# Will this change to a Trainium2 kernel pass its check?

The kernel runs 4 model parts in a row (deberta, vae, musicgen, opt350) on the 8 cores of one Trainium2 chip. It is written with Tile and Bass and kept as a source tree under src/, which a build step joins into one file. The check builds it, runs it in the instruction-level simulator with the race detector on, and compares the outputs with a reference. The source before the change passes.

## The change

~~~diff
--- a/src/common/vectors.py
+++ b/src/common/vectors.py
@@ -18,8 +18,9 @@
         if any(e[4] < P for e in self.entries):
             nc.vector.memset(rows[:n_rows, :], 0.0)
         for key, source, skip, n, width, columns in self.entries:
-            src = kit.ins[source][:].flatten()[skip : skip + n * width].rearrange("(n w) -> n w", w=width)
-            for c in columns:
+            pieces = [(source, skip, c) for c in columns] if isinstance(source, str) else source
+            for name, start, c in pieces:
+                src = kit.ins[name][:].flatten()[start : start + n * width].rearrange("(n w) -> n w", w=width)
                 engine.dma_start(out=rows[self.at[key] : self.at[key] + n, c : c + width], in_=src)
         ps = kit.bank(bank, [P, P], BF16, "vec")
         nc.tensor.transpose(ps[:, :n_rows], rows[:n_rows, :], kit.ident[:n_rows, :n_rows])
--- a/src/deberta/attention.py
+++ b/src/deberta/attention.py
@@ -6,10 +6,11 @@
 CHUNKS = ((0, 512), (512, 512), (1024, 256))
 UNITS = [(h, m) for m in range(5) for h in (0, 1)] + [(2, m) for m in range(5)]
 N = len(UNITS)
+PAIRS = [tuple(range(u, min(u + 2, N))) for u in range(0, N, 2)]
 SPLIT = 3
 KINDS = ("s", "cm", "exp", "rc", "nrm", "t0", "t1", "e0", "e1", "pv", "oev")
-def ends(u):
-    return UNITS[u][0] > 0
+def puts(pair):
+    return 1 if UNITS[pair[0]][0] == 0 else len(pair)
 class Pipeline:
     def __init__(self, kit):
         self.kit, self.ev = kit, Events(kit, "da", KINDS)
@@ -18,39 +19,47 @@
         self.high = kit.bank(7, [128, KB - SPLIT, 128], BF16, "high")
         self.neg = [kit.sb("d_neg", copy=i) for i in range(2)]
         self.prob = [kit.sb("d_P", copy=i) for i in range(3)]
-        self.turned = [kit.sb("d_PT", copy=i) for i in range(2)]
+        self.turned = [kit.sb("d_PT", copy=i) for i in range(4)]
         self.st = [kit.sb("d_st", copy=i) for i in range(4)]
         self.send = kit.state["d_send"]
         self.t0 = self.low[:].bitcast(BF16)[:, 0 : 128 * SPLIT].rearrange("p (b c) -> p b c", c=128)
         self.o = self.low[:, 256:384]
     def scores(self, u):
         kit, ev, (h, m) = self.kit, self.ev, UNITS[u]
-        QT, KTt, T = (kit.state[n] for n in ("d_QT", "d_KT", "d_T"))
-        t, rows, ps = h // 2, slice(64 * (h % 2), 64 * (h % 2) + 64), self.score[u % 2]
+        QT, swapped, KTt, T = (kit.state[n] for n in ("d_QT", "d_QT2", "d_KT", "d_T"))
+        ps, queries, t = self.score[u % 2], slice(128 * m, 128 * m + 128), h // 2
+        near = slice(64 * (h % 2), 64 * (h % 2) + 64)
+        far = slice(64 - near.start, 128 - near.start)
         ev.wait(kit.nc.tensor, "cm", u - 1)
-        q, j = QT[rows, t, 128 * m : 128 * m + 128], 1024 - 256 * m
-        for c0, n in CHUNKS:
+        for c, (c0, n) in enumerate(CHUNKS):
+            rows = far if c == 1 else near
+            q = swapped[rows, queries] if c == 1 and h < 2 else QT[rows, t, queries]
             kit.nc.tensor.matmul(ps[:, c0 : c0 + n], q, KTt[rows, t, c0 : c0 + n], start=True, stop=False)
+        j = 1024 - 256 * m
         for c0, n in CHUNKS:
             last = kit.nc.tensor.matmul(ps[:, c0 : c0 + n], kit.anti[:], T[:, h, j + c0 : j + c0 + n], start=False, stop=True)
         ev.mark("s", last)
     def turn(self, u):
         kit, ev = self.kit, self.ev
-        ev.wait(kit.nc.tensor, "nrm", u + 1)
+        put = sum(puts(pair) for pair in PAIRS if pair[-1] <= u - 2)
+        for kind, n in (("nrm", u + 1), ("e0", u), ("e1", u), ("oev", put)):
+            ev.wait(kit.nc.tensor, kind, n)
         for b in range(KB):
             out = self.t0[:, b] if b < SPLIT else self.high[:, b - SPLIT]
             last = kit.nc.tensor.transpose(out, self.prob[u % 3][:, 128 * b : 128 * b + 128], kit.ident[:])
             if b in (SPLIT - 1, KB - 1):
                 ev.mark("t0" if b < SPLIT else "t1", last)
-    def mix(self, u):
-        kit, ev, h = self.kit, self.ev, UNITS[u][0]
-        for kind, n in (("e0", u + 1), ("e1", u + 1), ("oev", sum(ends(i) for i in range(u)))):
+    def mix(self, p):
+        kit, ev, pair = self.kit, self.ev, PAIRS[p]
+        for kind, n in (("e0", pair[-1] + 1), ("e1", pair[-1] + 1), ("oev", sum(map(puts, PAIRS[:p])))):
             ev.wait(kit.nc.tensor, kind, n)
-        out = self.o[64 * (h % 2) : 64 * (h % 2) + 64]
         for b in range(KB):
-            last = kit.nc.tensor.matmul(
-                out, kit.state["d_V"][:, b, 64 * h : 64 * h + 64], self.turned[u % 2][:, b, :], start=b == 0, stop=b == KB - 1
-            )
+            for side, u in enumerate(pair):
+                h = UNITS[u][0]
+                last = kit.nc.tensor.matmul(
+                    self.o[64 * side : 64 * side + 64], kit.state["d_V"][:, b, 64 * h : 64 * h + 64], self.turned[u % 4][:, b, :],
+                    start=b == 0, stop=b == KB - 1,
+                )
         ev.mark("pv", last)
     def keep_warm(self, n):
         for _ in range(n):
@@ -69,17 +78,21 @@
     def move_low(self, u):
         v, ev = self.kit.nc.vector, self.ev
         ev.wait(v, "t0", u + 1)
-        ev.mark("e0", v.tensor_copy(self.turned[u % 2][:, 0:SPLIT, :], self.t0))
-    def put(self, u):
-        v, ev, (h, m) = self.kit.nc.vector, self.ev, UNITS[u]
-        ev.wait(v, "pv", u + 1)
-        t, rows = h // 2, slice(0, 128 if h < 2 else 64)
-        bias = VECS.column(self.kit, "v01" if h < 2 else "v2")
-        if m == 0:
-            out, n = self.send[rows, :, t, 64:80], 16
-        else:
-            out, n = self.send[rows, 2 * m - 2 : 2 * m, t, 0:64], 64
-        ev.mark("oev", v.tensor_scalar_add(out, self.o[rows].rearrange("p (s c) -> p s c", c=n), bias[rows, :]))
+        ev.mark("e0", v.tensor_copy(self.turned[u % 4][:, 0:SPLIT, :], self.t0))
+    def put(self, p):
+        v, ev, pair = self.kit.nc.vector, self.ev, PAIRS[p]
+        ev.wait(v, "pv", p + 1)
+        both = puts(pair) == 1 and len(pair) == 2
+        for side, u in enumerate(pair[:1] if both else pair):
+            h, m = UNITS[u]
+            rows = slice(0, 128) if both else slice(64 * side, 64 * side + 64)
+            to = rows if both else slice(0, 64)
+            bias = VECS.column(self.kit, "v01" if both else "v2")
+            if m == 0:
+                out, n = self.send[to, :, h // 2, 64:80], 16
+            else:
+                out, n = self.send[to, 2 * m - 2 : 2 * m, h // 2, 0:64], 64
+            ev.mark("oev", v.tensor_scalar_add(out, self.o[rows].rearrange("p (s c) -> p s c", c=n), bias[rows, :]))
     def exp(self, u):
         a, ev, st = self.kit.nc.scalar, self.ev, self.st[u % 4]
         ev.wait(a, "cm", u + 1)
@@ -87,23 +100,27 @@
     def move_high(self, u):
         a, ev = self.kit.nc.scalar, self.ev
         ev.wait(a, "t1", u + 1)
-        ev.mark("e1", a.copy(self.turned[u % 2][:, SPLIT:, :], self.high[:]))
+        ev.mark("e1", a.copy(self.turned[u % 4][:, SPLIT:, :], self.high[:]))
     def run(self):
         at = lambda u: 0 <= u < N
+        ending = {pair[-1]: p for p, pair in enumerate(PAIRS)}
         self.scores(0)
         for k in range(N + 3):
-            for f, u in ((self.mix, k - 3), (self.turn, k - 2), (self.scores, k + 1)):
+            p = ending.get(k - 3)
+            if p is not None:
+                self.mix(p)
+            for f, u in ((self.turn, k - 2), (self.scores, k + 1)):
                 at(u) and f(u)
             for f, u in ((self.divide, k - 2), (self.move_scores, k), (self.move_low, k - 2)):
                 at(u) and f(u)
-            at(k - 3) and ends(k - 3) and self.put(k - 3)
-            if k == N + 2:
-                self.keep_warm(26)
+            if p is not None:
+                self.put(p)
             for f, u in ((self.exp, k - 1), (self.move_high, k - 2)):
                 at(u) and f(u)
+        self.keep_warm(26)
     def tiles(self):
         st = self.kit.state
-        inputs = [st["d_QT"], st["d_KT"], st["d_T"], st["d_V"], self.kit.anti, self.kit.ident]
+        inputs = [st["d_QT"], st["d_QT2"], st["d_KT"], st["d_T"], st["d_V"], self.kit.anti, self.kit.ident]
         return {
             "pv": [*inputs, *self.turned, *self.prob], "cm": self.score, "e0": self.turned, "e1": [self.high, *self.turned],
             "exp": [*self.neg, *self.st, *self.prob], "nrm": [*self.prob, *self.st], "rc": self.st,
--- a/src/deberta/load.py
+++ b/src/deberta/load.py
@@ -4,12 +4,8 @@
 from src.deberta.config import H, KB, T_COLS
 from src.deberta.plan import VECS
 def weights(kit, engine, name, buf):
-    w = kit.sb(buf)
-    src = kit.ins[name][:, :].rearrange("(k p) n -> p k n", p=128)
-    engine.dma_start(out=w[:, :, 0:192], in_=src)
-    if w.shape[2] > 192:
-        engine.dma_start(out=w[:, :, 192:256], in_=src[:, :, 128:192])
-    kit.state[buf] = w
+    w = kit.state[buf] = kit.sb(buf)
+    engine.dma_start(out=w[:], in_=kit.ins[name][:, :].rearrange("(p k) n -> p k n", k=6))
 def run(kit):
     nc, ins = kit.nc, kit.ins
     x = ins["deberta_x"]
--- a/src/deberta/plan.py
+++ b/src/deberta/plan.py
@@ -5,6 +5,7 @@
 VECS = Pack("d_vecs", "d_load", "d_out", [
     ("q01", "deberta_b_q", 0, 1, 128, (0,)), ("q2", "deberta_b_q", 128, 1, 64, (0, 64)),
     ("k01", "deberta_b_k", 0, 1, 128, (0,)), ("k2", "deberta_b_k", 128, 1, 64, (0, 64)),
+    ("k10", (("deberta_b_k", 64, 0), ("deberta_b_k", 0, 64)), 0, 1, 64, ()),
     ("v01", "deberta_b_v", 0, 1, 128, (0,)), ("v2", "deberta_b_v", 128, 1, 64, (0, 64)),
     whole("o", "deberta_b_o", KT), whole("g_a", "deberta_g_a", KT), whole("b_a", "deberta_b_a", KT),
     whole("up", "deberta_b_up", FT), whole("down", "deberta_b_down", KT), whole("g_m", "deberta_g_m", KT), whole("b_m", "deberta_b_m", KT),
@@ -13,8 +14,10 @@
     return VECS.bufs() + [
         Buf("d_xn", (D,), BF16, "d_load", "d_qkv", copies=KB),
         Buf("d_xT", (KT, S), BF16, "d_load", "d_qkv"),
-        Buf("d_wq", (KT, 256), BF16, "d_load", "d_qkv"),
-        Buf("d_wk", (KT, 256), BF16, "d_load", "d_qkv"),
+        Buf("d_wq", (KT, 192), BF16, "d_load", "d_qkv"),
+        Buf("d_wk", (KT, 192), BF16, "d_load", "d_qkv"),
+        Buf("d_w2", (KT, 128), BF16, "d_load", "d_qkv", copies=2),
+        Buf("d_QT2", (640,), BF16, "d_qkv", "d_attn"),
         Buf("d_wv", (KT, 192), BF16, "d_load", "d_qkv"),
         Buf("d_T", (H, T_COLS), BF16, "d_load", "d_attn"),
         Buf("d_xo", (2, D), BF16, "d_load", "d_attn"),
@@ -24,7 +27,7 @@
         Buf("d_V", (KB, 192), BF16, "d_qkv", "d_attn"),
         Buf("d_P", (S,), BF16, "d_attn", "d_attn", copies=3),
         Buf("d_neg", (S,), F32, "d_attn", "d_attn", copies=2),
-        Buf("d_PT", (KB, 128), BF16, "d_attn", "d_attn", copies=2),
+        Buf("d_PT", (KB, 128), BF16, "d_attn", "d_attn", copies=4),
         Buf("d_st", (4,), F32, "d_attn", "d_attn", copies=4),
         Buf("d_send", (8, 2, 80), BF16, "d_attn", "d_mix"),
         Buf("d_recv", (8, 2, 80), BF16, "d_attn", "d_mix"),
--- a/src/deberta/qkv.py
+++ b/src/deberta/qkv.py
@@ -1,48 +1,86 @@
+from concourse import mybir
 from src.common.kit import ALU, BF16, ds
 from src.common.matmul import accumulate
-from src.deberta.config import KB, KT, S
+from src.deberta.config import D, KB, KT
 from src.deberta.plan import VECS
-def transpose_x(kit):
-    nc = kit.nc
-    xT = kit.sb("d_xT")
-    for b in range(KB):
-        ps = kit.bank(b % 4, [128, KT, 128], BF16, "xT")
+class Projections:
+    def __init__(self, kit):
+        self.kit, self.nc, st = kit, kit.nc, kit.state
+        self.wq, self.wk, self.wv = st["d_wq"], st["d_wk"], st["d_wv"]
+        self.xT, self.QT, self.QT2, self.KT, self.V = (kit.sb(n) for n in ("d_xT", "d_QT", "d_QT2", "d_KT", "d_V"))
+        st.update(d_QT=self.QT, d_QT2=self.QT2, d_KT=self.KT, d_V=self.V)
+        self.turns = 0
+    def pairs_of_heads(self):
+        self.wk10, self.wq22 = (self.kit.sb("d_w2", copy=i) for i in range(2))
+        for at, src in ((0, 64), (64, 0)):
+            self.nc.gpsimd.tensor_copy(self.wk10[:, :, at : at + 64], self.wk[:, :, src : src + 64])
+            self.nc.gpsimd.tensor_copy(self.wq22[:, :, at : at + 64], self.wq[:, :, 128:192])
+    def turn(self, blocks):
+        for b in blocks:
+            ps = self.kit.bank(self.turns % 2, [128, KT, 128], BF16, "xT")
+            for k in range(KT):
+                self.nc.tensor.transpose(ps[:, k, :], self.kit.state["d_xn"][b][:, k:D:KT], self.kit.ident[:])
+            copy = self.nc.scalar.copy if b % 2 else self.nc.vector.tensor_copy
+            copy(self.xT[:, :, 128 * b : 128 * b + 128], ps[:])
+            self.turns += 1
+    def keys(self, c0, n, w, bias, bank):
+        ps = self.kit.bank(bank, [128, n], name="k")
+        accumulate(self.nc, ps[:], ((w[:, k, 0:128], self.xT[:, k, c0 : c0 + n]) for k in range(KT)))
+        self.nc.scalar.add(self.KT[:, 0, c0 : c0 + n], ps[:], VECS.column(self.kit, bias))
+    def keys_third(self, bank):
+        w = self.wk[:, :, 128:192]
+        ps = [self.kit.bank(bank + i, [128, 512], name="k2") for i in range(2)]
         for k in range(KT):
-            nc.tensor.transpose(ps[:, k, :], kit.state["d_xn"][b][:, 128 * k : 128 * k + 128], kit.ident[:])
-        copy = nc.scalar.copy if b % 2 else nc.vector.tensor_copy
-        copy(xT[:, :, 128 * b : 128 * b + 128], ps[:])
-    kit.state["d_xT"] = xT
+            for i in range(2):
+                out = ps[i][64 * i : 64 * i + 64, :]
+                self.nc.tensor.matmul(out, w[:, k, :], self.xT[:, k, 512 * i : 512 * i + 512], start=k == 0, stop=k == KT - 1)
+        bias = VECS.column(self.kit, "k2")
+        for i in range(2):
+            rows = slice(64 * i, 64 * i + 64)
+            self.nc.scalar.add(self.KT[rows, 1, 512 * i : 512 * i + 512], ps[i][rows, :], bias[rows, :])
+        ps = self.kit.bank(bank, [128, 256], name="k2")
+        accumulate(self.nc, ps[0:64, :], ((w[:, k, :], self.xT[:, k, 1024:1280]) for k in range(KT)))
+        self.nc.scalar.add(self.KT[0:64, 1, 1024:1280], ps[0:64, :], bias[0:64, :])
+    def queries(self, t, w, bias, banks):
+        halves = self.xT[:].rearrange("p k (b two c) -> p k b two c", two=2, c=64)
+        hf = self.kit.pid("tensor") // 4
+        for bank, (b0, nb) in zip(banks, ((0, 2), (2, 8))):
+            ps = self.kit.bank(bank, [128, nb, 64], name="q")
+            rhs = halves[:, :, b0 : b0 + nb, ds(hf, 1), :]
+            accumulate(self.nc, ps[:], ((w[:, k, 0:128], rhs[:, k, :, 0, :]) for k in range(KT)))
+            out = self.QT[:, t, 64 * b0 : 64 * (b0 + nb)].rearrange("p (b c) -> p b c", c=64)
+            self.nc.vector.tensor_scalar(out, ps[:], VECS.column(self.kit, bias), 0.125, ALU.add, ALU.mult)
+    def swap(self):
+        for to, src in ((0, 64), (64, 0)):
+            self.nc.vector.tensor_copy(self.QT2[to : to + 64, :], self.QT[src : src + 64, 0, :])
+    def values(self, blocks):
+        for b in blocks:
+            ps = self.kit.bank(4 + b % 2, [128, 192], name="v")
+            accumulate(self.nc, ps[:], ((self.xT[:, k, 128 * b : 128 * b + 128], self.wv[:, k, :]) for k in range(KT)))
+            (self.nc.scalar.copy if b % 2 else self.nc.vector.tensor_copy)(self.V[:, b, :], ps[:])
 def own_rows_T(kit):
     nc, xo = kit.nc, kit.state["d_xo"]
-    xoT = kit.sb("d_xoT")
+    xoT = kit.state["d_xoT"] = kit.sb("d_xoT")
     for hf in range(2):
-        ps = kit.bank(4 + hf, [128, KT, 80], BF16, "xoT")
+        ps = kit.bank(hf, [128, KT, 80], BF16, "xoT")
         for k in range(KT):
             nc.tensor.transpose(ps[:, k, :], xo[0:80, hf, 128 * k : 128 * k + 128], kit.ident[0:80, 0:80])
         nc.vector.tensor_copy(xoT[:, :, 80 * hf : 80 * hf + 80], ps[:])
-    kit.state["d_xoT"] = xoT
 def run(kit):
-    nc = kit.nc
-    transpose_x(kit)
-    xT, wq, wk, wv = (kit.state[n] for n in ("d_xT", "d_wq", "d_wk", "d_wv"))
-    QT, KTt, V = kit.sb("d_QT"), kit.sb("d_KT"), kit.sb("d_V")
-    hf = kit.pid("tensor") // 4
-    halves = xT[:].rearrange("p k (b two c) -> p k b two c", two=2, c=64)
-    for t, (kq, kk) in enumerate((("q01", "k01"), ("q2", "k2"))):
-        for i, (c0, n) in enumerate(((0, 512), (512, 512), (1024, 256))):
-            ps = kit.bank(4 + (3 * t + i) % 4, [128, n], name="k")
-            accumulate(nc, ps[:], ((wk[:, k, 128 * t : 128 * t + 128], xT[:, k, c0 : c0 + n]) for k in range(KT)))
-            nc.scalar.add(KTt[:, t, c0 : c0 + n], ps[:], VECS.column(kit, kk))
-        for i, (b0, nb) in enumerate(((0, 2), (2, 8))):
-            ps = kit.bank(i, [128, nb, 64], name="q")
-            rhs = halves[:, :, b0 : b0 + nb, ds(hf, 1), :]
-            accumulate(nc, ps[:], ((wq[:, k, 128 * t : 128 * t + 128], rhs[:, k, :, 0, :]) for k in range(KT)))
-            out = QT[:, t, 64 * b0 : 64 * (b0 + nb)].rearrange("p (b c) -> p b c", c=64)
-            nc.vector.tensor_scalar(out, ps[:], VECS.column(kit, kq), 0.125, ALU.add, ALU.mult)
-    for b in range(KB):
-        ps = kit.bank(2 + b % 2, [128, 192], name="v")
-        accumulate(nc, ps[:], ((xT[:, k, 128 * b : 128 * b + 128], wv[:, k, :]) for k in range(KT)))
-        nc.vector.tensor_copy(V[:, b, :], ps[:])
-    own_rows_T(kit)
-    kit.state.update(d_QT=QT, d_KT=KTt, d_V=V)
+    p = Projections(kit)
+    p.pairs_of_heads()
+    with kit.tc.manual_schedule(engines={mybir.EngineType.PE}):
+        p.turn(range(0, 4))
+        p.keys(0, 512, p.wk, "k01", 2)
+        p.turn(range(4, 8))
+        p.keys(512, 512, p.wk10, "k10", 3)
+        p.values(range(0, 4))
+        p.turn(range(8, 10))
+        p.keys(1024, 256, p.wk, "k01", 2)
+        p.queries(0, p.wq, "q01", (6, 7))
+        p.swap()
+        p.values(range(4, 10))
+        p.queries(1, p.wq22, "q2", (6, 7))
+        p.keys_third(2)
+        own_rows_T(kit)
 
~~~

## Review

Nothing has been printed yet. This call reads src/deberta/attention.py before the change: which engine runs each step of the Pipeline, and which waits and marks guard d_PT, the score banks and the low and high banks?

~~~text
$ cat -n src/deberta/attention.py | sed -n '1,80p'
1	from src.common import exchange
2	from src.common.events import Events
3	from src.common.kit import ACT, ALU, BF16, F32
4	from src.deberta.config import KB, S
5	from src.deberta.plan import VECS
6	CHUNKS = ((0, 512), (512, 512), (1024, 256))
7	UNITS = [(h, m) for m in range(5) for h in (0, 1)] + [(2, m) for m in range(5)]
8	N = len(UNITS)
9	SPLIT = 3
10	KINDS = ("s", "cm", "exp", "rc", "nrm", "t0", "t1", "e0", "e1", "pv", "oev")
11	def ends(u):
12	    return UNITS[u][0] > 0
13	class Pipeline:
14	    def __init__(self, kit):
15	        self.kit, self.ev = kit, Events(kit, "da", KINDS)
16	        self.score = [kit.bank(3 * i, [128, S], name="s") for i in range(2)]
17	        self.low = kit.bank(6, [128, 512], F32, "low")
18	        self.high = kit.bank(7, [128, KB - SPLIT, 128], BF16, "high")
19	        self.neg = [kit.sb("d_neg", copy=i) for i in range(2)]
20	        self.prob = [kit.sb("d_P", copy=i) for i in range(3)]
21	        self.turned = [kit.sb("d_PT", copy=i) for i in range(2)]
22	        self.st = [kit.sb("d_st", copy=i) for i in range(4)]
23	        self.send = kit.state["d_send"]
24	        self.t0 = self.low[:].bitcast(BF16)[:, 0 : 128 * SPLIT].rearrange("p (b c) -> p b c", c=128)
25	        self.o = self.low[:, 256:384]
26	    def scores(self, u):
27	        kit, ev, (h, m) = self.kit, self.ev, UNITS[u]
28	        QT, KTt, T = (kit.state[n] for n in ("d_QT", "d_KT", "d_T"))
29	        t, rows, ps = h // 2, slice(64 * (h % 2), 64 * (h % 2) + 64), self.score[u % 2]
30	        ev.wait(kit.nc.tensor, "cm", u - 1)
31	        q, j = QT[rows, t, 128 * m : 128 * m + 128], 1024 - 256 * m
32	        for c0, n in CHUNKS:
33	            kit.nc.tensor.matmul(ps[:, c0 : c0 + n], q, KTt[rows, t, c0 : c0 + n], start=True, stop=False)
34	        for c0, n in CHUNKS:
35	            last = kit.nc.tensor.matmul(ps[:, c0 : c0 + n], kit.anti[:], T[:, h, j + c0 : j + c0 + n], start=False, stop=True)
36	        ev.mark("s", last)
37	    def turn(self, u):
38	        kit, ev = self.kit, self.ev
39	        ev.wait(kit.nc.tensor, "nrm", u + 1)
40	        for b in range(KB):
41	            out = self.t0[:, b] if b < SPLIT else self.high[:, b - SPLIT]
42	            last = kit.nc.tensor.transpose(out, self.prob[u % 3][:, 128 * b : 128 * b + 128], kit.ident[:])
43	            if b in (SPLIT - 1, KB - 1):
44	                ev.mark("t0" if b < SPLIT else "t1", last)
45	    def mix(self, u):
46	        kit, ev, h = self.kit, self.ev, UNITS[u][0]
47	        for kind, n in (("e0", u + 1), ("e1", u + 1), ("oev", sum(ends(i) for i in range(u)))):
48	            ev.wait(kit.nc.tensor, kind, n)
49	        out = self.o[64 * (h % 2) : 64 * (h % 2) + 64]
50	        for b in range(KB):
51	            last = kit.nc.tensor.matmul(
52	                out, kit.state["d_V"][:, b, 64 * h : 64 * h + 64], self.turned[u % 2][:, b, :], start=b == 0, stop=b == KB - 1
53	            )
54	        ev.mark("pv", last)
55	    def keep_warm(self, n):
56	        for _ in range(n):
57	            self.kit.nc.tensor.matmul(self.score[0][:, 0:512], self.kit.ones[:], self.kit.filler[:], start=True, stop=True)
58	    def divide(self, u):
59	        v, ev, st, prob = self.kit.nc.vector, self.ev, self.st[u % 4], self.prob[u % 3]
60	        ev.wait(v, "exp", u + 1)
61	        ev.mark("rc", v.reciprocal(st[:, 2:3], st[:, 1:2]))
62	        ev.wait(v, "rc", u + 1)
63	        ev.mark("nrm", v.tensor_scalar_mul(prob[:], prob[:], st[:, 2:3]))
64	    def move_scores(self, u):
65	        v, ev = self.kit.nc.vector, self.ev
66	        ev.wait(v, "s", u + 1)
67	        low = self.st[u % 4][:, 0:1]
68	        ev.mark("cm", v.tensor_scalar(self.neg[u % 2][:], self.score[u % 2][:], -1.0, 3.0e38, ALU.mult, ALU.min, accum_out=low))
69	    def move_low(self, u):
70	        v, ev = self.kit.nc.vector, self.ev
71	        ev.wait(v, "t0", u + 1)
72	        ev.mark("e0", v.tensor_copy(self.turned[u % 2][:, 0:SPLIT, :], self.t0))
73	    def put(self, u):
74	        v, ev, (h, m) = self.kit.nc.vector, self.ev, UNITS[u]
75	        ev.wait(v, "pv", u + 1)
76	        t, rows = h // 2, slice(0, 128 if h < 2 else 64)
77	        bias = VECS.column(self.kit, "v01" if h < 2 else "v2")
78	        if m == 0:
79	            out, n = self.send[rows, :, t, 64:80], 16
80	        else:
~~~

These lines showed PE running scores, turn and mix, the vector engine running divide, move_scores, move_low and put, and waits by kind and count. Hazards to settle include the 4-deep d_PT, o and t0 sharing bank 6, event counts, d_w2 and d_QT2 placement, weight row order, bank reuse in qkv, and the manual PE order. What do exp, move_high, run and tiles do?

~~~text
$ cat -n src/deberta/attention.py | sed -n '80,150p'
80	        else:
81	            out, n = self.send[rows, 2 * m - 2 : 2 * m, t, 0:64], 64
82	        ev.mark("oev", v.tensor_scalar_add(out, self.o[rows].rearrange("p (s c) -> p s c", c=n), bias[rows, :]))
83	    def exp(self, u):
84	        a, ev, st = self.kit.nc.scalar, self.ev, self.st[u % 4]
85	        ev.wait(a, "cm", u + 1)
86	        ev.mark("exp", a.activation(self.prob[u % 3][:], self.neg[u % 2][:], ACT.Exp, bias=st[:, 0:1], scale=-1.0, accum_out=st[:, 1:2]))
87	    def move_high(self, u):
88	        a, ev = self.kit.nc.scalar, self.ev
89	        ev.wait(a, "t1", u + 1)
90	        ev.mark("e1", a.copy(self.turned[u % 2][:, SPLIT:, :], self.high[:]))
91	    def run(self):
92	        at = lambda u: 0 <= u < N
93	        self.scores(0)
94	        for k in range(N + 3):
95	            for f, u in ((self.mix, k - 3), (self.turn, k - 2), (self.scores, k + 1)):
96	                at(u) and f(u)
97	            for f, u in ((self.divide, k - 2), (self.move_scores, k), (self.move_low, k - 2)):
98	                at(u) and f(u)
99	            at(k - 3) and ends(k - 3) and self.put(k - 3)
100	            if k == N + 2:
101	                self.keep_warm(26)
102	            for f, u in ((self.exp, k - 1), (self.move_high, k - 2)):
103	                at(u) and f(u)
104	    def tiles(self):
105	        st = self.kit.state
106	        inputs = [st["d_QT"], st["d_KT"], st["d_T"], st["d_V"], self.kit.anti, self.kit.ident]
107	        return {
108	            "pv": [*inputs, *self.turned, *self.prob], "cm": self.score, "e0": self.turned, "e1": [self.high, *self.turned],
109	            "exp": [*self.neg, *self.st, *self.prob], "nrm": [*self.prob, *self.st], "rc": self.st,
110	            "oev": [self.low, self.send, st["d_vecs"]],
111	        }
112	def run(kit):
113	    kit.state["d_send"] = kit.sb("d_send")
114	    kit.nc.vector.memset(kit.state["d_send"][64:128, :, 1, :], 0.0)
115	    p, done = Pipeline(kit), {}
116	    with kit.tc.tile_critical(name="d_attention", done=done):
117	        p.run()
118	        p.ev.close(done, p.tiles())
119	    recv = kit.state["d_recv"] = kit.sb("d_recv")
120	    exchange.scatter(kit, recv[:], p.send[:], "R p S t c -> S p R t c")
~~~

The tail showed that exp and move_high run on the scalar engine and that tiles() hands per-kind lists to ev.close. Where does src/ hold events and the allocator, by file list?

~~~text
$ wc -l src/*
    1 src/NAME
  206 src/build.py
   62 src/common/arena.py
   28 src/common/consts.py
   14 src/common/events.py
   41 src/common/exchange.py
   39 src/common/groupnorm.py
   28 src/common/kit.py
    5 src/common/matmul.py
   36 src/common/norms.py
   10 src/common/order.py
    8 src/common/softmax.py
   27 src/common/stream.py
   34 src/common/vectors.py
    9 src/common/warm.py
  120 src/deberta/attention.py
   17 src/deberta/config.py
   45 src/deberta/ffn.py
   10 src/deberta/layer.py
   50 src/deberta/load.py
   35 src/deberta/output.py
   46 src/deberta/plan.py
   47 src/deberta/qkv.py
    6 src/main.py
   93 src/musicgen/attention.py
    7 src/musicgen/config.py
   28 src/musicgen/ffn.py
    8 src/musicgen/layer.py
   34 src/musicgen/load.py
   41 src/musicgen/plan.py
   73 src/opt350/attention.py
   10 src/opt350/config.py
   34 src/opt350/ffn.py
   33 src/opt350/load.py
   40 src/opt350/plan.py
   39 src/schedule.py
   68 src/vae/attention.py
    5 src/vae/config.py
   75 src/vae/conv.py
   15 src/vae/layer.py
   30 src/vae/load.py
   40 src/vae/plan.py
 1597 total
~~~

The file list showed src/common/events.py with 14 lines. How do mark, wait and close count the semaphores?

~~~text
$ cat -n src/common/events.py | sed -n '1,14p'
1	class Events:
2	    def __init__(self, kit, prefix, kinds):
3	        self.sems = {k: kit.tc.alloc_semaphore(f"{prefix}_{k}") for k in kinds}
4	        self.count = dict.fromkeys(kinds, 0)
5	    def mark(self, kind, inst):
6	        inst.then_inc(self.sems[kind], 1)
7	        self.count[kind] += 1
8	        return inst
9	    def wait(self, engine, kind, n):
10	        if n > 0:
11	            engine.wait_ge(self.sems[kind], n)
12	    def close(self, done, tiles):
13	        for kind, sem in self.sems.items():
14	            done[(sem, self.count[kind])] = list(tiles.get(kind, ()))
~~~

The file list named src/common/arena.py with 62 lines. How are SBUF addresses assigned to a Buf, and what size limit or overlap rule applies?

~~~text
$ cat -n src/common/arena.py | sed -n '1,62p'
1	from dataclasses import dataclass
2	from concourse import mybir
3	import concourse.bass as bass
4	from src.common.kit import F32, P
5	LIMIT = 207 * 1024
6	ALIGN = 64
7	@dataclass
8	class Buf:
9	    name: str
10	    shape: tuple
11	    dtype: object
12	    first: str
13	    last: str
14	    copies: int = 1
15	    offset: int = -1
16	    def bytes(self):
17	        n = mybir.dt.size(self.dtype)
18	        for d in self.shape:
19	            n *= d
20	        return -(-n // ALIGN) * ALIGN
21	def _first_fit(bufs, at):
22	    placed, offsets = [], {}
23	    for b in bufs:
24	        lo, hi, need = at[b.first], at[b.last], b.bytes() * b.copies
25	        assert lo <= hi, b.name
26	        busy = sorted((offsets[o.name], offsets[o.name] + o.bytes() * o.copies) for o in placed if at[o.first] <= hi and at[o.last] >= lo)
27	        off = 0
28	        for s, e in busy:
29	            if off + need <= s:
30	                break
31	            off = max(off, e)
32	        offsets[b.name] = off
33	        placed.append(b)
34	    return max(offsets[b.name] + b.bytes() * b.copies for b in bufs), offsets
35	def plan(bufs, stages):
36	    at = {s: i for i, s in enumerate(stages)}
37	    size, span = (lambda b: b.bytes() * b.copies), (lambda b: at[b.last] - at[b.first])
38	    keys = [lambda b: (-size(b), at[b.first]), lambda b: (-span(b), -size(b)), lambda b: -size(b) * (1 + span(b)), lambda b: (at[b.first], -size(b))]
39	    top, offsets = min((_first_fit(sorted(bufs, key=k), at) for k in keys), key=lambda r: r[0])
40	    assert top <= LIMIT, f"SBUF plan needs {top} bytes of {LIMIT}"
41	    for b in bufs:
42	        b.offset = offsets[b.name]
43	    return {b.name: b for b in bufs}
44	class Arena:
45	    def __init__(self, tc, sb_pool, ps_pool, table):
46	        self.tc, self.sb_pool, self.ps_pool, self.table = tc, sb_pool, ps_pool, table
47	        self.count = 0
48	    def sb(self, name, copy=0, shape=None, dtype=None):
49	        b = self.table[name]
50	        assert copy < b.copies
51	        self.count += 1
52	        return self.sb_pool.tile(
53	            [P, *(shape or b.shape)], dtype or b.dtype, name=f"{name}_{self.count}", offset=b.offset + copy * b.bytes()
54	        )
55	    def bank(self, first, shape, dtype=F32, name="ps"):
56	        self.count += 1
57	        return self.ps_pool.tile(list(shape), dtype, name=f"{name}_{self.count}", offset=first * 2048)
58	def pools(tc):
59	    return (
60	        tc.tile_pool(name="sb", bufs=1),
61	        tc.tile_pool(name="ps", bufs=1, space=bass.MemoryType.PSUM),
62	    )
~~~

The arena checks one limit. The file list named src/deberta/plan.py with 46 lines. Which buffers live in which phases, and does the changed set raise the peak?

~~~text
$ cat -n src/deberta/plan.py | sed -n '1,46p'
1	from src.common.arena import Buf
2	from src.common.kit import BF16, F32
3	from src.common.vectors import Pack, whole
4	from src.deberta.config import COLS, D, FF, FT, H, KB, KT, S, T_COLS
5	VECS = Pack("d_vecs", "d_load", "d_out", [
6	    ("q01", "deberta_b_q", 0, 1, 128, (0,)), ("q2", "deberta_b_q", 128, 1, 64, (0, 64)),
7	    ("k01", "deberta_b_k", 0, 1, 128, (0,)), ("k2", "deberta_b_k", 128, 1, 64, (0, 64)),
8	    ("v01", "deberta_b_v", 0, 1, 128, (0,)), ("v2", "deberta_b_v", 128, 1, 64, (0, 64)),
9	    whole("o", "deberta_b_o", KT), whole("g_a", "deberta_g_a", KT), whole("b_a", "deberta_b_a", KT),
10	    whole("up", "deberta_b_up", FT), whole("down", "deberta_b_down", KT), whole("g_m", "deberta_g_m", KT), whole("b_m", "deberta_b_m", KT),
11	])
12	def bufs():
13	    return VECS.bufs() + [
14	        Buf("d_xn", (D,), BF16, "d_load", "d_qkv", copies=KB),
15	        Buf("d_xT", (KT, S), BF16, "d_load", "d_qkv"),
16	        Buf("d_wq", (KT, 256), BF16, "d_load", "d_qkv"),
17	        Buf("d_wk", (KT, 256), BF16, "d_load", "d_qkv"),
18	        Buf("d_wv", (KT, 192), BF16, "d_load", "d_qkv"),
19	        Buf("d_T", (H, T_COLS), BF16, "d_load", "d_attn"),
20	        Buf("d_xo", (2, D), BF16, "d_load", "d_attn"),
21	        Buf("d_xoT", (KT, COLS), BF16, "d_load", "d_mix"),
22	        Buf("d_QT", (2, 640), BF16, "d_qkv", "d_attn"),
23	        Buf("d_KT", (2, S), BF16, "d_qkv", "d_attn"),
24	        Buf("d_V", (KB, 192), BF16, "d_qkv", "d_attn"),
25	        Buf("d_P", (S,), BF16, "d_attn", "d_attn", copies=3),
26	        Buf("d_neg", (S,), F32, "d_attn", "d_attn", copies=2),
27	        Buf("d_PT", (KB, 128), BF16, "d_attn", "d_attn", copies=2),
28	        Buf("d_st", (4,), F32, "d_attn", "d_attn", copies=4),
29	        Buf("d_send", (8, 2, 80), BF16, "d_attn", "d_mix"),
30	        Buf("d_recv", (8, 2, 80), BF16, "d_attn", "d_mix"),
31	        Buf("d_wo", (4, 2, D), BF16, "d_load", "d_mix"),
32	        Buf("d_up", (KT, FF), BF16, "d_load", "d_ffn"),
33	        Buf("d_down", (FT, D), BF16, "d_load", "d_ffn"),
34	        Buf("d_v", (KT, COLS), F32, "d_mix", "d_out"),
35	        Buf("d_vb", (KT, COLS), BF16, "d_mix", "d_out"),
36	        Buf("d_sq", (KT, COLS), BF16, "d_mix", "d_out"),
37	        Buf("d_mean", (COLS,), F32, "d_mix", "d_out"),
38	        Buf("d_rstd", (COLS,), F32, "d_mix", "d_out"),
39	        Buf("d_x1", (KT, COLS), BF16, "d_mix", "d_out"),
40	        Buf("d_hid", (FT, COLS), BF16, "d_ffn", "d_ffn"),
41	        Buf("d_yT", (KT, COLS), BF16, "d_ffn", "m_self"),
42	        Buf("d_yn", (D,), BF16, "v_c1", "end"),
43	        Buf("d_ys", (2, D), BF16, "v_c1", "end"),
44	        Buf("d_land", (8, D), BF16, "v_c1", "end"),
45	        Buf("d_tiny", (2, D), BF16, "v_c1", "end"),
46	    ]
~~~

The file list named src/schedule.py with 39 lines. In which order are the phases of all parts emitted, and where do the d_load, d_qkv and d_attn phases stand?

~~~text
$ cat -n src/schedule.py | sed -n '1,39p'
1	from src.common import arena, consts, stream
2	from src.deberta import config as d_config, layer as d_layer, load as d_load, output as d_output, plan as d_plan
3	from src.musicgen import config as m_config, layer as m_layer, load as m_load, plan as m_plan
4	from src.opt350 import attention as o_attention, config as o_config, ffn as o_ffn, load as o_load, plan as o_plan
5	from src.vae import config as v_config, layer as v_layer, load as v_load, plan as v_plan
6	STAGES = [
7	    "d_load", "d_qkv", "d_attn", "d_mix", "d_ffn", "d_out", "v_c1", "v_c2", "v_qkv", "v_attn", "v_out",
8	    "m_self", "m_cross", "m_ffn", "o_qkv", "o_attn", "end",
9	]
10	def shard_spec():
11	    return {**d_config.SHARDS, **v_config.SHARDS, **m_config.SHARDS, **o_config.SHARDS}
12	def run(kit):
13	    bufs = consts.bufs(STAGES[0], STAGES[-1]) + d_plan.bufs() + v_plan.bufs() + m_plan.bufs() + o_plan.bufs()
14	    table = arena.plan(bufs, STAGES)
15	    sb_pool, ps_pool = arena.pools(kit.tc)
16	    with sb_pool as sb, ps_pool as ps:
17	        kit.arena = arena.Arena(kit.tc, sb, ps, table)
18	        consts.build(kit)
19	        loads = d_load.LOADS + v_load.LOADS + m_load.LOADS + o_load.LOADS
20	        kit.stream = stream.Stream(kit, loads)
21	        d_layer.run(kit, lambda: constants(kit))
22	        v_layer.run(kit)
23	        kit.stream.issue("o_V", gate=kit.marks["v_kvs"])
24	        m_layer.hand_over(kit)
25	        m_load.memory(kit)
26	        d_output.rows(kit)
27	        m_layer.run(kit, [lambda: between_self_and_cross(kit), lambda: v_layer.store(kit)])
28	        o_attention.run(kit)
29	        o_ffn.run(kit)
30	def constants(kit):
31	    for vecs in (v_plan.VECS, m_plan.VECS, o_plan.VECS):
32	        vecs.load(kit, kit.nc.gpsimd, 7)
33	    v_load.constants(kit)
34	    m_load.constants(kit)
35	    o_load.constants(kit)
36	def between_self_and_cross(kit):
37	    o_load.turn_keys(kit)
38	    kit.stream.issue("o_down", gate=kit.marks["m_in"])
39	    d_output.run(kit)
~~~

Attention lines 45 to 54 put one accumulation at a time into o; the change interleaves two on disjoint partitions of bank 6. Do the pages in docs/ say how start, stop and interleaved accumulations in one PSUM bank behave, and how manual schedules treat an engine?

~~~text
$ grep -rnE 'start=True|start flag|interleav|manual_schedule|zero region|accumulation group' docs
(library or docs, not printed)
~~~

The docs grep pointed to the Tile page, among other pages. start=True clears the has_written bits, not the data, of one bank in the written 32-partition quadrants, so the pair at partitions 0:64 and 64:128 in attention bank 6 does not disturb itself. What else does the manual schedule page require of PE instructions, and what can it deadlock on?

~~~text
$ cat -n docs/trainium-docs/programming-models/02-tile.md | sed -n '156,215p'
(library or docs, not printed)
~~~

The manual schedule page allows waits to be added by Tile and keeps PE order; item 4 of the Tile page warns about two PE row tiles in one PSUM bank. src/deberta/plan.py needs more SBUF in d_qkv and d_attn. How large are the vae buffers live in the early stages, in src/vae/plan.py of 40 lines?

~~~text
$ cat -n src/vae/plan.py | sed -n '1,40p'
1	from src.common.arena import Buf
2	from src.common.kit import BF16, F32
3	from src.common.vectors import Pack, whole
4	from src.vae.config import C, KT, POS
5	VECS = Pack("v_vecs", "d_load", "v_out", [whole(k, "vae_" + k, KT) for k in (
6	    "g_r1", "b_r1", "b_c1c", "time", "g_r2", "b_r2", "b_c2c", "g_at", "b_at", "b_q", "b_k", "b_v")])
7	def bufs():
8	    sq = (KT, C)
9	    return VECS.bufs() + [
10	        Buf("v_c1", (3, *sq), BF16, "d_attn", "v_c1"),
11	        Buf("v_c2", (3, *sq), BF16, "d_attn", "v_c2"),
12	        Buf("v_wq", sq, BF16, "d_attn", "v_qkv"),
13	        Buf("v_wk", sq, BF16, "d_attn", "v_qkv"),
14	        Buf("v_wv", sq, BF16, "d_attn", "v_qkv"),
15	        Buf("v_wo", sq, BF16, "d_attn", "v_out"),
16	        Buf("v_bo", (C,), BF16, "d_attn", "v_out"),
17	        Buf("v_mask", (18,), F32, "d_load", "v_c2"),
18	        Buf("v_group", (128,), F32, "d_load", "v_qkv"),
19	        Buf("v_mhalf", (KT,), F32, "d_load", "v_qkv"),
20	        Buf("v_xT", (KT, 128), BF16, "d_ffn", "v_qkv"),
21	        Buf("v_ex", (KT, 4), F32, "v_c1", "v_qkv", copies=3),
22	        Buf("v_all", (8, KT, 4), F32, "v_c1", "v_qkv", copies=3),
23	        Buf("v_gn", (136,), F32, "v_c1", "v_qkv", copies=3),
24	        Buf("v_stat", (KT, 6), F32, "v_c1", "v_qkv", copies=3),
25	        Buf("v_ends", (2, KT), F32, "v_c1", "v_c2"),
26	        Buf("v_wide", (KT, 130), BF16, "v_c1", "v_c2", copies=2),
27	        Buf("v_x2", (KT, 128), F32, "v_c2", "v_out"),
28	        Buf("v_x2n", (C,), F32, "v_c2", "v_out"),
29	        Buf("v_h", (KT, 128), BF16, "v_qkv", "v_qkv"),
30	        Buf("v_bias", (4, KT), F32, "v_c1", "v_qkv"),
31	        Buf("v_qT", (KT, 128), BF16, "v_qkv", "v_attn"),
32	        Buf("v_kv", (C,), BF16, "v_qkv", "v_attn", copies=2),
33	        Buf("v_kvs", (8, C), BF16, "v_qkv", "v_attn", copies=2),
34	        Buf("v_P", (POS,), BF16, "v_attn", "v_attn"),
35	        Buf("v_PT", (8, 128), BF16, "v_attn", "v_attn"),
36	        Buf("v_st", (4,), F32, "v_attn", "v_attn"),
37	        Buf("v_mixT", (KT, 128), BF16, "v_attn", "v_out"),
38	        Buf("v_y1", (C,), BF16, "v_out", "end"),
39	        Buf("v_land", (8, C), BF16, "v_out", "end"),
40	    ]
~~~

The SBUF limit of src/common/arena.py line 5 is 207 times 1024 bytes. How large are the opt350 buffers live in the early stages, in src/opt350/plan.py of 40 lines?

~~~text
$ cat -n src/opt350/plan.py | sed -n '1,40p'
1	from src.common.arena import Buf
2	from src.common.kit import BF16, F32
3	from src.common.vectors import Pack, whole
4	from src.opt350.config import B, D, FF, FT, KT
5	VECS = Pack("o_vecs", "d_load", "end", [whole(k, "opt350_b_" + k, 1) for k in ("q", "k")] + [whole("b_up", "opt350_b_up", FT)] + [
6	    whole(k, "opt350_" + k, KT) for k in ("b_o", "g_a", "b_a", "b_down", "g_m", "b_m")])
7	def bufs():
8	    cols = (KT, B)
9	    return VECS.bufs() + [
10	        *(Buf("o_w" + n, (KT, 128), BF16, "v_attn", "o_qkv") for n in ("q", "k", "v")),
11	        Buf("o_wo", (KT, D), BF16, "v_attn", "o_attn"),
12	        Buf("o_up", (KT, FF), BF16, "v_attn", "end"),
13	        Buf("o_down", (FT, D), BF16, "v_attn", "end"),
14	        Buf("o_bv", (128,), BF16, "v_attn", "o_qkv"),
15	        Buf("o_K", (B, 128), BF16, "v_attn", "m_cross"),
16	        Buf("o_V", (B, 128), BF16, "v_attn", "o_attn"),
17	        Buf("o_KT", (B, 129), BF16, "m_self", "o_attn"),
18	        Buf("o_Q", (B, 64), BF16, "d_load", "o_attn"),
19	        Buf("o_vs", (128,), BF16, "d_load", "o_attn"),
20	        Buf("o_diag", (B, 2), BF16, "d_load", "o_attn"),
21	        Buf("o_new", (B, 2), BF16, "o_attn", "o_attn"),
22	        Buf("o_xT", cols, BF16, "o_qkv", "end"),
23	        Buf("o_P", (129,), BF16, "o_attn", "o_attn"),
24	        Buf("o_PT", (64,), BF16, "o_attn", "o_attn"),
25	        Buf("o_st", (4,), F32, "o_attn", "o_attn"),
26	        Buf("o_pn", (1,), F32, "o_attn", "o_attn"),
27	        Buf("o_mixT", (B,), BF16, "o_attn", "o_attn"),
28	        Buf("o_mixes", (8, B), BF16, "o_attn", "o_attn"),
29	        Buf("o_v", cols, F32, "o_attn", "end", copies=2),
30	        Buf("o_vb", cols, BF16, "o_attn", "end", copies=2),
31	        Buf("o_sq", cols, BF16, "o_attn", "end", copies=2),
32	        Buf("o_ln", (2, B), F32, "o_attn", "end", copies=2),
33	        Buf("o_x1", cols, BF16, "o_attn", "end"),
34	        Buf("o_hf", (FT, B), F32, "o_attn", "end"),
35	        Buf("o_hid", (FT, B), BF16, "o_attn", "end"),
36	        Buf("o_part", cols, F32, "o_attn", "end"),
37	        Buf("o_parts", (8, *cols), F32, "o_attn", "end"),
38	        Buf("o_y3T", cols, BF16, "end", "end"),
39	        Buf("o_y3", (D,), BF16, "end", "end"),
40	    ]
~~~

The SBUF sums need the dimensions used in the plan files. What are COLS, T_COLS, C and POS?

~~~text
$ grep -rnE '^[A-Z_0-9, ]+ = [^{]*$' src
src/opt350/config.py:2:B, D, FF, PAST = 24, 1024, 512, 128
src/opt350/config.py:3:KT, FT = D // 128, FF // 128
src/opt350/config.py:4:EPS = 0
src/opt350/plan.py:5:VECS = Pack("o_vecs", "d_load", "end", [whole(k, "opt350_b_" + k, 1) for k in ("q", "k")] + [whole("b_up", "opt350_b_up", FT)] + [
src/opt350/attention.py:42:    PT = kit.sb("o_PT")
src/opt350/load.py:13:LOADS = [Load("o_K", cache_parts("opt350_k_past")), Load("o_V", cache_parts("opt350_v_past"))]
src/deberta/config.py:1:S, D, FF = 1280, 768, 3072
src/deberta/config.py:2:H, E = 3, 64
src/deberta/config.py:3:KT, KB, FT = D // 128, S // 128, FF // 128
src/deberta/config.py:4:M = 5
src/deberta/config.py:5:COLS, HALF = 160, 80
src/deberta/config.py:6:T_COLS = S + 1024
src/deberta/config.py:7:EPS = 0
src/deberta/config.py:8:QUAD = ("core_b", "hbm")
src/deberta/plan.py:5:VECS = Pack("d_vecs", "d_load", "d_out", [
src/deberta/attention.py:6:CHUNKS = ((0, 512), (512, 512), (1024, 256))
src/deberta/attention.py:7:UNITS = [(h, m) for m in range(5) for h in (0, 1)] + [(2, m) for m in range(5)]
src/deberta/attention.py:8:N = len(UNITS)
src/deberta/attention.py:9:SPLIT = 3
src/deberta/attention.py:10:KINDS = ("s", "cm", "exp", "rc", "nrm", "t0", "t1", "e0", "e1", "pv", "oev")
src/deberta/load.py:30:    T = kit.sb("d_T")
src/deberta/load.py:50:LOADS = [Load("d_wo", wo_parts), tiles("d_up", "deberta_w_up", 1), tiles("d_down", "deberta_w_down", 6)]
src/musicgen/config.py:2:T, D, MEM, FF = 128, 1024, 768, 512
src/musicgen/config.py:3:H, E = 2, 64
src/musicgen/config.py:4:KT, MT, FT = D // 128, MEM // 128, FF // 128
src/musicgen/config.py:5:EPS = 1e-05
src/musicgen/config.py:6:HUGE = 3.0e38
src/musicgen/plan.py:5:VECS = Pack("m_vecs", "d_load", "m_ffn", [whole(k, "musicgen_" + k, KT) for k in ("g_a", "b_a", "g_c", "b_c", "g_m", "b_m")])
src/musicgen/attention.py:57:    PT = kit.sb("m_PT")
src/musicgen/load.py:7:LOADS = [Load("m_mem", lambda ins: [((slice(None),), ins["musicgen_mem"][:, :])])]
src/vae/config.py:1:C, KT, POS = 512, 4, 1024
src/vae/config.py:2:EPS = 1e-06
src/vae/config.py:3:SCALE = 0.044194174
src/vae/config.py:4:HALF = 64
src/vae/plan.py:5:VECS = Pack("v_vecs", "d_load", "v_out", [whole(k, "vae_" + k, KT) for k in (
src/vae/conv.py:5:FIRST, SECOND = (0, 1, 2, 3), (4, 5, 6, 0)
src/vae/attention.py:52:    PT = kit.sb("v_PT")
src/vae/load.py:29:LOADS = [Load("v_c1", conv_parts("vae_w_c1")), Load("v_c2", conv_parts("vae_w_c2"))]
src/schedule.py:6:STAGES = [
src/common/kit.py:3:BF16 = mybir.dt.bfloat16
(56 lines in all)
~~~

Two points stay open: the partition shift of vector outputs, for which no lib check was read, and first-fit placement, worked by hand only. Does the changed kernel pass the check?

## Verdict

1. The change pairs value products, deepens d_PT to four, swaps heads for score chunk 1, reorders weight rows, and fixes PE order in qkv.
2. d_PT: move_low(u) waits t0(u). The matmuls of the pair holding u-4 stand before turn(u) on PE, so slot u%4 is free.
3. Bank 6: mix waits e0, e1 and all earlier puts; turn(u) waits e0 and e1 of u-1, and nrm(u), which the vector engine marks after the due put. Interleaved starts lie in different quadrants, so neither clears the other.
4. Counts: pv reaches 8; oev reaches 5+2+2+1=10. Each awaited mark is issued in an earlier or non-circular step, so no cycle appears.
5. Values: row p*6+k of the weights meets column k::6 of x. Chunk 1 uses wk10 with bias k10 and QT2; for head 2, wq22 puts the queries in both halves, while keys_third puts the keys of chunk 1 in rows 64 to 127 and the others in rows 0 to 63.
6. Row tiles: near and far matmuls write separate banks, then full matmuls follow.
7. qkv: Tile adds data waits, and the written PE order needs no bank that only a later PE instruction frees.
8. Memory weighs most. Size-ordered first fit puts d_PT at 83968 to 94208 in the range d_xn and d_xT leave. Partition-shifted vector outputs stay open, likely legal.

Forecast: passes.

## The check

~~~text
tile_stack_deberta_vae_musicgen_opt350.py: 40 modules, 1487 lines
Relative error of output 0 in the simulator: 3.255e-03
Relative error of output 1 in the simulator: 3.977e-03
Relative error of output 2 in the simulator: 4.698e-03
Relative error of output 3 in the simulator: 1.023e-02
1 passed
~~~

## What the pass rests on

The run answered that the changed kernel passes, with four outputs compared, so the shifted writes did not fail. The new turn() wait on e1 now stands alone for odd units, since mix no longer precedes them. Does taking only that wait away make the transposes into bank 7 unordered with the scalar copy?

In turn(u), the wait for e1 at u guards the bank 7 tile high: the scalar engine must finish move_high(u-1) before PE transposes unit u over it. For odd u no mix stands between turn(u-1) and turn(u). The nrm wait reaches back to exp(u), which the scalar engine issues before move_high(u-1), so it does not cover that copy. Without the e1 wait, the PE write and the scalar read of high have no order, and the race detector should report a data race.

~~~diff
--- a/src/deberta/attention.py
+++ b/src/deberta/attention.py
@@ -42,7 +42,7 @@
     def turn(self, u):
         kit, ev = self.kit, self.ev
         put = sum(puts(pair) for pair in PAIRS if pair[-1] <= u - 2)
-        for kind, n in (("nrm", u + 1), ("e0", u), ("e1", u), ("oev", put)):
+        for kind, n in (("nrm", u + 1), ("e0", u), ("oev", put)):
             ev.wait(kit.nc.tensor, kind, n)
         for b in range(KB):
             out = self.t0[:, b] if b < SPLIT else self.high[:, b - SPLIT]
~~~

The build succeeds, and the simulator stops with a PSUM bank conflict between a PE transpose of an odd unit and the scalar copy in move_high, on the bank 7 tile high.

~~~text
tile_stack_deberta_vae_musicgen_opt350.py: 40 modules, 1487 lines
E   concourse.bass_interp.WorkerRaceCondition: Worker process crashed during simulation: 1 (exit code 1), 2 (exit code 1), 3 (exit code 1), 4 (exit code 1), 5 (exit code 1), 6 (exit code 1), 7 (exit code 1), 8 (exit code 1)
E   Worker 1 raised bass_rust.PsumBankConflict: PSUM bank conflict (core 0): PE WRITE(high_97_584) and the earlier Activation READ(high_97_584) both use PSUM bank 7, partitions 0-31, and nothing orders them: the earlier instruction is Activation instruction #27 and engine PE is only synchronized with Activation instructions through #26. Two engines may not access one 2048-byte PSUM bank within the same 32-partition quadrant at the same time, reads included and whether or not their bytes overlap (here partitions 0-127 on Activation and 0-127 on PE): the bank is one single-ported RAM per partition and the hardware does not arbitrate. On trn2 the NEFF runs to completion and NRT reports TRAINIUM_NC_ERROR_TYPE_PSUM_COLLISION (NRT_EXEC_COMPLETED_WITH_ERR, code 1004), a colliding read can return corrupted data and a colliding Activation or DVE write is mostly dropped; measured for every pairing of a PE write, an Activation read or write and a DVE read or write in one block, clean across quadrants and across banks. Order the two with a semaphore wait, or put them on different banks. (neuron-
E   Prior Instruction I-654 : ACT TensorCopy wait:S[DVE_88]>=30 out=[dt.bfloat16@d_PT_103_590_set+384:[[1280, 128], [1, 896]]] in=[dt.bfloat16@high_97_584_set:[[896, 128], [1, 896]]]  update:S[da_e1]++1 layer=timed_kernel
E   Current Instruction I-660 :  PE Matmult out=[dt.bfloat16@high_97_584_set:[[896, 128], [1, 128]]] in=[dt.bfloat16@c_ident_1_100_set:[[128, 128], [1, 128]], dt.bfloat16@d_P_101_588_set+384:[[1280, 128], [1, 128]]] start_tensor_calc=True stop_tensor_calc=True is_transpose=True tile_size=(128, 128) tile_position=(0, 0)  layer=timed_kernel
E   Prior READ AP: PhysicalAccessPattern(ap=[[896, 128], [1, 896]], offset=0, dtype=dt.bfloat16, dynamic_ap_info=None, memref='high_97_584', memsetref='high_97_584_set', shape_register=None, bass_ap=None)
E   Current WRITE AP: PhysicalAccessPattern(ap=[[896, 128], [1, 128]], offset=0, dtype=dt.bfloat16, dynamic_ap_info=None, memref='high_97_584', memsetref='high_97_584_set', shape_register=None, bass_ap=None)
E   Prior Instruction Traceback:
E     File "test_sim_stack_deberta_vae_musicgen_opt350.py", line 1161, in test_tile_stack_deberta_vae_musicgen_opt350
E       _rtest()
E     File "test_sim_stack_deberta_vae_musicgen_opt350.py", line 867, in test_tile_stack_deberta_vae_musicgen_opt350
E       _ret = tile_stack_deberta_vae_musicgen_opt350_kernel(tc, ins, outs)
E     File "src/main.py:6, in tile_stack_deberta_vae_musicgen_opt350_kernel
E       schedule__run(common_kit__Kit(tc, ins, outs))
E     File "src/schedule.py:21, in schedule__run
E       deberta_layer__run(kit, lambda: schedule__constants(kit))
E     File "src/deberta/layer.py:8, in deberta_layer__run
E       deberta_attention__run(kit)
E     File "src/deberta/attention.py:134, in deberta_attention__run
E       p.run()
E     File "src/deberta/attention.py:119, in run
E       at(u) and f(u)
E     File "src/deberta/attention.py:103, in move_high
E       ev.mark("e1", a.copy(self.turned[u % 4][:, deberta_attention__SPLIT:, :], self.high[:]))
E   Current Instruction Traceback:
E     File "test_sim_stack_deberta_vae_musicgen_opt350.py", line 1161, in test_tile_stack_deberta_vae_musicgen_opt350
E       _rtest()
E     File "test_sim_stack_deberta_vae_musicgen_opt350.py", line 867, in test_tile_stack_deberta_vae_musicgen_opt350
E       _ret = tile_stack_deberta_vae_musicgen_opt350_kernel(tc, ins, outs)
E     File "src/main.py:6, in tile_stack_deberta_vae_musicgen_opt350_kernel
E       schedule__run(common_kit__Kit(tc, ins, outs))
E     File "src/schedule.py:21, in schedule__run
E       deberta_layer__run(kit, lambda: schedule__constants(kit))
E     File "src/deberta/layer.py:8, in deberta_layer__run
E       deberta_attention__run(kit)
E     File "src/deberta/attention.py:134, in deberta_attention__run
E       p.run()
E     File "src/deberta/attention.py:113, in run
E       at(u) and f(u)
E     File "src/deberta/attention.py:49, in turn
E       last = kit.nc.tensor.transpose(out, self.prob[u % 3][:, 128 * b : 128 * b + 128], kit.ident[:])
E   (The other workers' errors are in this exception's `raised`, and on stderr.)
1 failed
~~~

## Why

In src/deberta/attention.py before the change, mix(u-1) waited for e1 at u before turn(u) transposed into high, the bank 7 tile. The change calls mix once per pair, so for odd u no mix stands between turn(u-1) and turn(u), and turn(u) waits for e1 itself. With that wait the changed kernel passed. With only that wait removed, the run stopped with a PSUM bank conflict: nothing ordered PE's write of high after the scalar engine's read in move_high. The runs do not isolate the d_PT depth, the SBUF placement, the swapped heads or the PE order in src/deberta/qkv.py.

To carry away: in both passing versions PE waited for e1 of unit u-1 before the transposes of turn(u), for each u above 0, and the version without turn's wait failed.

Read before the verdict: src/deberta/attention.py:1-80, src/deberta/attention.py:80-150, src/common/events.py:1-14, src/common/arena.py:1-62, src/deberta/plan.py:1-46, src/schedule.py:1-39, docs/trainium-docs/programming-models/02-tile.md:156-215, src/vae/plan.py:1-40, src/opt350/plan.py:1-40.
